# Will this change to a Trainium2 kernel pass its check?

The kernel runs 3 model parts in a row (whispd, granmoe, helium) on the 8 cores of one Trainium2 chip. It is written with Tile and Bass and kept as a source tree under src/, which a build step joins into one file. The check builds it, runs it in the instruction-level simulator with the race detector on, and compares the outputs with a reference. The source before the change passes.

## The change

~~~diff
--- a/src/pace.py
+++ b/src/pace.py
@@ -4,9 +4,9 @@
     ("wup.5", 8, (("kv.vals", 6),)),
     ("wd0.2", 8, (("cross.mix_t", 1),)),
     ("wd1.1", 8, (("mlp.part", 2),)),
-    ("wd1.3", 8, (("hand.act", 1), ("hand.dve", 1))),
+    ("wd1.3", 8, (("hand.t", 1),)),
 )
-EVEN = ("wd0.1", 6)
+EVEN = ("wd0.1", 7)
 def set(loads):
     steps, ahead, even = {name: (n, after) for name, n, after in STEPS}, loads[0].ahead, RING
     for load in loads:
--- a/src/schedule.py
+++ b/src/schedule.py
@@ -47,12 +47,12 @@
     cross_kv.turned(k, 0, index)
     cross_kv.lifted(k, 0)
     norms.first_gains(k)
+    norms.turn_in(k)
+    cross_kv.product_keys(k, 0, index)
     qkv.seed(k)
     biases.keys(k)
-    norms.turn_in(k)
+    consts.around_values(k)
     biases.keys_kept(k)
-    consts.around_values(k)
-    cross_kv.product_keys(k, 0, index)
     cross_kv.keys_copied(k, 0)
     consts.below_keys(k, 0, 4)
     cross_kv.product_values(k, 0, index)
~~~

## Review

The change edits src/pace.py and src/schedule.py. This opens src/pace.py: what do STEPS, EVEN and set do with the names wd1.3, hand.act and hand.dve, and with the number in EVEN?

~~~text
$ cat -n src/pace.py | sed -n '1,60p'
1	from src.common.stream import RING
2	STEPS = (
3	    ("wco.0", 6, ()),
4	    ("wup.5", 8, (("kv.vals", 6),)),
5	    ("wd0.2", 8, (("cross.mix_t", 1),)),
6	    ("wd1.1", 8, (("mlp.part", 2),)),
7	    ("wd1.3", 8, (("hand.act", 1), ("hand.dve", 1))),
8	)
9	EVEN = ("wd0.1", 6)
10	def set(loads):
11	    steps, ahead, even = {name: (n, after) for name, n, after in STEPS}, loads[0].ahead, RING
12	    for load in loads:
13	        ahead, after = steps.pop(load.name, (ahead, ()))
14	        even = EVEN[1] if load.name == EVEN[0] else even
15	        load.ahead, load.even, load.after = ahead, min(ahead, even), (*after, *load.after)
16	    assert not steps, steps
~~~

The file showed that STEPS sets ahead from a named load on, until the next step, and adds after-waits to the named load, and EVEN changes load.even from wd0.1 onward, capped by ahead. This opens src/common/stream.py: how do RING, ahead, even and after place and order the weight loads?

~~~text
$ cat -n src/common/stream.py | sed -n '1,80p'
1	RING = 8
2	class Load:
3	    def __init__(self, name, dst, src, after=(), ahead=RING):
4	        self.name, self.dst, self.src, self.after, self.ahead, self.even = name, dst, src, after, ahead, ahead
5	def slot(k, i):
6	    return k.sem(f"stream.{i % RING}")
7	def complete(k, engine, i):
8	    engine.wait_ge(slot(k, i), 16 * (i // RING + 1))
9	def issue(k, loads, first=0, end=None):
10	    for i, load in list(enumerate(loads))[first:end]:
11	        if load.even < load.ahead:
12	            before = i - load.even
13	            k.sp.wait_op(slot(k, before), _even_only(k, 16 * (before // RING + 1)), "sem-ge")
14	        for name, count in load.after:
15	            k.sp.wait_ge(k.sem(name), count)
16	        for before in sorted({i - load.ahead, i - RING}):
17	            if before >= 0:
18	                complete(k, k.sp, before)
19	        k.sp.dma_start(out=load.dst, in_=load.src).then_inc(slot(k, i), 16)
20	def _even_only(k, count):
21	    if not hasattr(k, "sp_counts"):
22	        k.sp_counts, k.sp_rank = {}, k.sp.partition_id()
23	    if count not in k.sp_counts:
24	        k.sp_counts[count] = k.sp.snap(count - k.sp_rank % 2 * count)
25	    return k.sp_counts[count]
26	def need(k, engine, index, name):
27	    complete(k, engine, index[name])
~~~

The file showed that sp waits on each named semaphore in load.after, then on slot completions, before a dma_start, and that even adds a wait for even cores. This asks where src/ names the hand semaphores: who increments hand.t, hand.act and hand.dve, and who waits?

~~~text
$ grep -rnE 'hand\b|"hand|hand\.' src
src/pace.py:7:    ("wd1.3", 8, (("hand.act", 1), ("hand.dve", 1))),
src/whispd/handover.py:29:    last.then_inc(k.sem("hand.pe"), 1)
src/whispd/handover.py:30:    wait(k, k.dve, ("hand.pe", 1))
src/whispd/handover.py:31:    k.dve.tensor_copy(out=t.own_t[:].rearrange("p s j -> p (s j)"), in_=k.ps[2][:, 0 : OWN * len(CHUNKS)]).then_inc(k.sem("hand.t"), 1)
src/whispd/handover.py:32:    wait(k, k.pool, ("hand.t", 1))
src/whispd/handover.py:36:        chain(k.pe, k.ps[bank][0:OWN, 0 : hi - lo], [(t.fold24[:], t.slices[:, lo:hi])], opens=True).then_inc(k.sem("hand.pe"), 1)
src/whispd/handover.py:38:    wait(k, k.act, ("hand.pe", 2))
src/whispd/handover.py:39:    k.act.copy(out=t.own[:, 0:512], in_=k.ps[3][0:OWN, :]).then_inc(k.sem("hand.act"), 1)
src/whispd/handover.py:40:    wait(k, k.dve, ("hand.pe", 3))
src/whispd/handover.py:41:    k.dve.tensor_copy(out=t.own[:, 512:768], in_=k.ps[1][0:OWN, 0:256]).then_inc(k.sem("hand.dve"), 1)
src/whispd/handover.py:43:    wait(k, k.pool, ("hand.act", 1), ("hand.dve", 1), ("moe.hid", 3))
src/granmoe/tokens.py:37:    wait(k, k.pe, ("moe.sq", 1), ("hand.act", 1))
src/granmoe/experts.py:45:    wait(k, k.pe, ("consts.dve", 9), ("hand.act", 1), ("hand.dve", 1))
~~~

The result showed hand.t incremented at src/whispd/handover.py line 31, hand.act at 39 and hand.dve at 41, with waits by pool, pe and sp. This opens the first part of src/schedule.py: in what order do the engines receive the calls that the change moves?

~~~text
$ cat -n src/schedule.py | sed -n '1,80p'
1	from src import pace
2	from src.common import consts, exchange, stream, tables, vectors, warm
3	from src.common.order import wait
4	from src.granmoe import combine, experts, fold
5	from src.granmoe import loads as granmoe_loads
6	from src.granmoe import tokens as granmoe_tokens
7	from src.helium import attend, cache, output
8	from src.helium import loads as helium_loads
9	from src.helium import qkv as helium_qkv
10	from src.helium import tokens as helium_tokens
11	from src.whispd import biases, cross_attn, cross_kv, cross_q, handover, loads, mlp, norms, out_proj, qkv, self_attn
12	NORM = 28
13	def emit(k):
14	    every = loads.weights(k) + granmoe_loads.weights(k) + helium_loads.weights(k)
15	    pace.set(every)
16	    index = {load.name: i for i, load in enumerate(every)}
17	    enter(k, every)
18	    whispd(k, index)
19	    granmoe(k, index)
20	    helium(k, index)
21	    settle(k)
22	def enter(k, every):
23	    vectors.fetch(k, k.act, "gain", loads.group(k, "gain"))
24	    stream.issue(k, every)
25	    tables.logs(k)
26	    k.locate()
27	    wait(k, k.pe, ("consts.warm", 1))
28	    warm.spin(k, 26, bank=3, on=k.t.turn_all)
29	    vectors.fetch(k, k.pool, "keys", loads.group(k, "keys"))
30	    consts.emit(k)
31	    vectors.fetch(k, k.pool, "values", loads.group(k, "values"))
32	    vectors.fetch(k, k.pool, "out", loads.below_x(k))
33	    exchange.meet(k)
34	    for name in ("cross", "mlp"):
35	        vectors.fetch(k, k.pool, name, loads.group(k, name))
36	    vectors.fetch(k, k.pool, "granmoe", granmoe_loads.vectors(k))
37	    vectors.fetch(k, k.pool, "helium", helium_loads.vectors(k))
38	def whispd(k, index):
39	    self_attention(k, index)
40	    cross_attention(k, index)
41	    feed_forward(k, index)
42	def self_attention(k, index):
43	    t = k.t
44	    wait(k, k.pe, ("consts.pool", 1), ("consts.dve", 2))
45	    norms.statistics(k, index)
46	    norms.normalize(k)
47	    cross_kv.turned(k, 0, index)
48	    cross_kv.lifted(k, 0)
49	    norms.first_gains(k)
50	    qkv.seed(k)
51	    biases.keys(k)
52	    norms.turn_in(k)
53	    biases.keys_kept(k)
54	    consts.around_values(k)
55	    cross_kv.product_keys(k, 0, index)
56	    cross_kv.keys_copied(k, 0)
57	    consts.below_keys(k, 0, 4)
58	    cross_kv.product_values(k, 0, index)
59	    cross_kv.values_copied(k, 0)
60	    qkv.queries(k, index)
61	    qkv.keys(k, index)
62	    qkv.values(k, index)
63	    self_attn.scores(k)
64	    self_attn.maxima(k)
65	    cross_kv.turned(k, 1, index)
66	    cross_kv.lifted(k, 1)
67	    consts.below_keys(k, 4, 10)
68	    warm.spin(k, 6, bank=0)
69	    self_attn.rows(k)
70	    biases.values(k)
71	    self_attn.shift(k)
72	    warm.spin(k, 5, bank=0)
73	    self_attn.mix(k)
74	    cross_kv.product_keys(k, 1, index)
75	    warm.spin(k, 8, bank=3)
76	    self_attn.turned(k)
77	    cross_kv.keys_copied(k, 1)
78	    out_proj.gather(k, "heads", t.mix_t, t.mix_all, ("self.dve", 7))
79	    source_tiles(k, index)
80	    out_proj.project(k, "heads", index, "wo", t.mix_all)
~~~

These lines showed norms.turn_in and product_keys for piece 0 moving, by the diff, ahead of qkv.seed and biases.keys; product_keys also moves ahead of consts.around_values, which turn_in already preceded. The hazards are pe order, PSUM bank sharing, semaphore counts and even pacing. This asks in src/whispd/cross_kv.py which banks and semaphores product_keys and keys_copied use.

~~~text
$ cat -n src/whispd/cross_kv.py | sed -n '1,53p'
1	from src.common import exchange
2	from src.common.matmul import chain
3	from src.common.order import wait
4	from src.common.stream import need
5	from src.common.transpose import turn
6	from src.whispd import biases
7	from src.whispd.config import E, HEADS, WIDE
8	from src.whispd.qkv import pair_and_third
9	OWN = 6
10	PIECES = ((0, 2, 0), (2, 4, 1), (4, 5, 1), (5, 6, 1))
11	ARRIVED = [2 * exchange.ACROSS * sum(n == m for _, _, m in PIECES) for n in (0, 1)]
12	KEYS = (6, 0, 6, 5, 6, 5)
13	VALUES = (0, 2, 3, 2, 3, 2)
14	def values(t, i):
15	    return t.values_c[:, i, 0 : HEADS * WIDE].rearrange("p (h e) -> p h e", h=HEADS)
16	def turned(k, i, index):
17	    t = k.t
18	    need(k, k.pe, index, f"mem.{(0, 1, 1, 3, 3, 3)[i]}")
19	    wait(k, k.pe, ("kv.mem_t", i))
20	    turn(k.pe, [(k.pb[7][:, c * 128 : c * 128 + 128], t.mem[:, i, c:768:6]) for c in range(6)], t.ident).then_inc(k.sem("kv.turned"), 1)
21	def lifted(k, i):
22	    t = k.t
23	    wait(k, k.act, ("kv.turned", i + 1), ("kv.pv", max(i - 1, 0)))
24	    k.act.copy(out=t.mem_t[:, i % 2], in_=k.pb[7][:, 0:768].rearrange("p (c r) -> p c r", c=6)).then_inc(k.sem("kv.mem_t"), 1)
25	def product_keys(k, i, index):
26	    t, ps, mem_t = k.t, k.ps[KEYS[i]], k.t.mem_t[:, i % 2]
27	    if i == 0:
28	        need(k, k.pe, index, "wck.0")
29	    wait(k, k.pe, ("kv.keys", max(2 * i - 2, 0)), ("kv.mem_t", i + 1))
30	    for n, (out, cols) in enumerate(pair_and_third(ps, 128)):
31	        last = chain(k.pe, out, [(t.wck[:, c, cols], mem_t[:, c, :]) for c in range(6)], opens=n == 0)
32	    last.then_inc(k.sem("kv.pk"), 1)
33	def product_values(k, i, index):
34	    t, mem_t = k.t, k.t.mem_t[:, i % 2]
35	    if i == 0:
36	        need(k, k.pe, index, "wcv.0")
37	    wait(k, k.pe, ("kv.vals", max(i - 1, 0)), ("kv.mem_t", i + 1))
38	    chain(k.pe, k.ps[VALUES[i]][:, 0:192], [(mem_t[:, c, :], t.wcv[:, c, :]) for c in range(6)], opens=True).then_inc(k.sem("kv.pv"), 1)
39	def keys_copied(k, i):
40	    wait(k, k.dve, ("kv.pk", i + 1), ("bias.dve", 2))
41	    biases.keys_out(k, k.t.keys_c[0:E, i], k.ps[KEYS[i]], 0, 128, k.sem("kv.keys"))
42	def values_copied(k, i):
43	    wait(k, k.act, ("kv.pv", i + 1), *((("consts.dve", 3),) if i == 0 else ()))
44	    by_head = k.ps[VALUES[i]][:, 0:192].rearrange("r (h e) -> r h e", h=HEADS)
45	    k.act.copy(out=values(k.t, i)[:, :, 0:E], in_=by_head).then_inc(k.sem("kv.vals"), 1)
46	def piece(k, n):
47	    t, (lo, hi, count) = k.t, PIECES[n]
48	    wait(k, k.pool, ("kv.keys", 2 * hi), ("kv.vals", hi))
49	    flat = lambda ap: ap.rearrange("p i h e -> p (i h e)")
50	    exchange.across_halves(k, f"kv.in{count}", [
51	        (flat(t.keys_c[0:E, OWN + lo : OWN + hi]), flat(t.keys_c[0:E, lo:hi])),
52	        tuple(t.values_c[:, a + lo : a + hi].rearrange("p i w -> p (i w)") for a in (OWN, 0)),
53	    ])
~~~

This opens src/whispd/norms.py: what do turn_in and first_gains do, on which engines, banks and semaphores?

~~~text
$ cat -n src/whispd/norms.py | sed -n '1,34p'
1	from src.common import prenorm
2	from src.common.order import wait
3	from src.common.stream import need
4	from src.whispd import config as c
5	from src.whispd.out_proj import residual
6	def _of(k, first):
7	    return k.t.gains[:, first : first + 6]
8	def _tiles(k):
9	    return [[(k.t.x[0:96, i, lo : lo + 384], lo, []) for lo in (0, 384)] for i in range(2)]
10	def statistics(k, index):
11	    need(k, k.dve, index, "x")
12	    prenorm.statistics(k, "ln_a", _tiles(k))
13	def normalize(k):
14	    prenorm.normalize(k, "ln_a", _tiles(k))
15	def first_gains(k):
16	    t = k.t
17	    k.dve.wait_ge(k.sem("vec.gain"), 32)
18	    k.dve.tensor_copy(out=t.gains[:, 0:12], in_=t.gains_in[:, 0:12]).then_inc(k.sem("gains.dve"), 1)
19	def turn_in(k):
20	    t = k.t
21	    k.dve.wait_ge(k.sem("gains.dve"), 1)
22	    k.act.wait_ge(k.sem("gains.dve"), 1)
23	    ready = [[("ln_a.dve", 8 + 2 * i), ("consts.pool", 1)] for i in range(2)]
24	    prenorm.transposed(k, "ln_a", 2, _of(k, c.GAIN_A), _of(k, c.BIAS_A), 2, t.h_t, ready)
25	def other_gains(k):
26	    wait(k, k.dve, ("vec.cross", 48), ("vec.mlp", 80))
27	    k.dve.tensor_copy(out=k.t.gains[:, 12:36], in_=k.t.gains_in[:, 12:36]).then_inc(k.sem("gains.dve"), 1)
28	    k.dve.wait_ge(k.sem("gains.dve"), 2)
29	    k.act.wait_ge(k.sem("gains.dve"), 2)
30	def before_cross(k):
31	    wait(k, k.pe, ("kv.vals", 6))
32	    prenorm.residual(k, "ln_c", residual(k, "heads"), _of(k, c.GAIN_C), _of(k, c.BIAS_C), 2, k.t.h_t[:, :, 0:96])
33	def before_mlp(k):
34	    prenorm.residual(k, "ln_m", residual(k, "heads2"), _of(k, c.GAIN_M), _of(k, c.BIAS_M), 2, k.t.h_t[:, :, 0:96])
~~~

The schedule also moves qkv.seed behind norms.turn_in. This opens src/whispd/qkv.py: which bank does seed write, and on what does it wait?

~~~text
$ cat -n src/whispd/qkv.py | sed -n '1,42p'
1	from src.common.kinds import ds
2	from src.common.matmul import chain, row
3	from src.common.order import wait
4	from src.common.prenorm import ORDER, ready
5	from src.common.stream import need
6	from src.whispd import biases
7	from src.whispd.config import B_Q, E, ROWS
8	def pair_and_third(bank, n):
9	    return ((bank[:, 0:n], slice(0, 2 * E)), (bank[0:E, n : 2 * n], slice(2 * E, 3 * E)))
10	def seed(k):
11	    wait(k, k.pe, ("vec.keys", 48))
12	    for i, (out, cols) in enumerate(pair_and_third(k.ps[4], ROWS)):
13	        row(k.pe, out, k.t.rows[0:1, B_Q + cols.start : B_Q + cols.stop], k.t.ones[0:1, 0:ROWS], opens=i == 0)
14	def queries(k, index):
15	    t, act, bank = k.t, k.sem("qkv.act"), k.ps[4]
16	    need(k, k.pe, index, "wq.0")
17	    mine = ds(k.at.pe_rows, ROWS)
18	    for out, cols in pair_and_third(bank, ROWS):
19	        for c in ORDER:
20	            if cols.start == 0:
21	                ready(k, k.pe, "ln_a", c)
22	            last = chain(k.pe, out, [(t.wq[:, c, cols], t.h_t[:, c, mine])])
23	    last.then_inc(k.sem("qkv.pe"), 1)
24	    k.act.wait_ge(k.sem("qkv.pe"), 1)
25	    k.act.copy(out=t.queries[0:E, 0:3:2, :], in_=bank[0:E, 0 : 2 * ROWS].rearrange("e (h q) -> e h q", h=2)).then_inc(act, 1)
26	    k.act.copy(out=t.queries[0:E, 1, :], in_=bank[E : 2 * E, 0:ROWS]).then_inc(act, 1)
27	def keys(k, index):
28	    t, pe = k.t, k.pe
29	    need(k, pe, index, "wk.0")
30	    for i, (out, cols) in enumerate(pair_and_third(k.ps[2], 2 * ROWS)):
31	        last = chain(pe, out, [(t.wk[:, c, cols], t.h_t[:, c, :]) for c in range(6)], opens=i == 0)
32	    last.then_inc(k.sem("qkv.pe"), 1)
33	    wait(k, k.dve, ("qkv.pe", 2), ("bias.dve", 2))
34	    biases.keys_out(k, t.keys[0:E], k.ps[2], 1, 2 * ROWS, k.sem("qkv.dve"))
35	def values(k, index):
36	    t, pe, bank = k.t, k.pe, k.ps[3]
37	    need(k, pe, index, "wv.0")
38	    for j in range(2):
39	        last = chain(pe, bank[0:ROWS, j * 192 : j * 192 + 192], [(t.h_t[:, c, j * 96 : j * 96 + 96], t.wv[:, c, :]) for c in range(6)], opens=j == 0)
40	    last.then_inc(k.sem("qkv.pe"), 1)
41	    k.act.wait_ge(k.sem("qkv.pe"), 3)
42	    k.act.copy(out=t.values[:, :, :, 0:E], in_=bank[0:ROWS, 0:384].rearrange("r (j h e) -> r j h e", j=2, h=3)).then_inc(k.sem("qkv.act"), 1)
~~~

The schedule places biases.keys after product_keys and swaps biases.keys_kept with consts.around_values. This opens src/whispd/biases.py: which engines, banks and semaphores do keys and keys_kept use?

~~~text
$ cat -n src/whispd/biases.py | sed -n '1,30p'
1	from src.common.kinds import ADD
2	from src.common.matmul import row
3	from src.common.order import wait
4	from src.whispd.config import B_CK, B_CV, B_K, B_V, E
5	def keys(k):
6	    t, bank = k.t, k.ps[5]
7	    for n, first in enumerate((B_CK, B_K)):
8	        for h in range(3):
9	            at, column = E if h == 1 else 0, 3 * n + h
10	            last = row(k.pe, bank[at : at + E, column : column + 1], t.rows[0:1, first + h * E : first + h * E + E], t.ones[0:1, 0:1], opens=column < 2)
11	    last.then_inc(k.sem("bias.pe"), 1)
12	def keys_kept(k):
13	    wait(k, k.dve, ("bias.pe", 1))
14	    by_head = k.ps[5][:, 0:6].rearrange("e (n h) -> e n h", n=2)
15	    for some, heads in ((slice(0, E), slice(0, 3, 2)), (slice(E, 2 * E), slice(1, 2))):
16	        k.dve.tensor_copy(out=k.t.k_bias[some, :, heads], in_=by_head[some, :, heads]).then_inc(k.sem("bias.dve"), 1)
17	def values(k):
18	    t, bank = k.t, k.ps[1]
19	    wait(k, k.pe, ("vec.values", 32))
20	    for n, first in enumerate((B_CV, B_V)):
21	        last = row(k.pe, bank[:, 192 * n : 192 * n + 192], t.ones[0:1, 0:128], t.rows[0:1, first : first + 192], opens=n == 0)
22	    last.then_inc(k.sem("bias.pe"), 1)
23	    wait(k, k.dve, ("bias.pe", 2))
24	    k.dve.tensor_copy(out=t.v_bias[:].rearrange("p n v -> p (n v)"), in_=bank[:, 0:384]).then_inc(k.sem("bias.dve"), 1)
25	def keys_out(k, out, bank, n, width, sem):
26	    t, dve = k.t, k.dve
27	    both = bank[0:E, 0 : 2 * width].rearrange("e (h r) -> e h r", h=2)
28	    wide = t.k_bias[0:E, n, 0:3:2].rearrange("e (h o) -> e h o", o=1).broadcast_to([E, 2, width])
29	    dve.tensor_tensor(out=out[:, 0:3:2, :], in0=both, in1=wide, op=ADD).then_inc(sem, 1)
30	    dve.tensor_scalar(out=out[:, 1, :], in0=bank[E : 2 * E, 0:width], scalar1=t.k_bias[E : 2 * E, n, 1:2], scalar2=None, op0=ADD).then_inc(sem, 1)
~~~

The files showed seed on bank 4, keys on bank 5, product_keys(0) on bank 6 and turned on bank 7. This opens src/common/prenorm.py: which banks and waits does transposed use?

~~~text
$ cat -n src/common/prenorm.py | sed -n '1,61p'
1	from src.common import warm
2	from src.common.kinds import ADD, FN, MUL, SUB
3	from src.common.order import wait
4	from src.common.transpose import turn
5	EPS = 1e-5
6	def statistics(k, name, tiles):
7	    t, d = k.t, k.sem(name + ".dve")
8	    for i, tile in enumerate(tiles):
9	        for j, (src, _, waits) in enumerate(tile):
10	            wait(k, k.dve, *waits)
11	            k.dve.bn_stats(out=t.ln_stats[:, i, j, :], in_=src).then_inc(d, 1)
12	        k.dve.wait_ge(d, 3 * i + 2)
13	        k.dve.bn_aggr(out=t.ln_mean[:, i, :], in_=t.ln_stats[:, i].rearrange("p a b -> p (a b)")).then_inc(d, 1)
14	        rstd(k, name, i)
15	def rstd(k, name, i):
16	    t, a = k.t, k.sem(name + ".act")
17	    wait(k, k.act, (name + ".dve", 3 * i + 3))
18	    k.act.activation(out=t.ln_rstd[:, i : i + 1], in_=t.ln_mean[:, i, 1:2], func=FN.Ln, bias=EPS).then_inc(a, 1)
19	    k.act.wait_ge(a, 2 * i + 1)
20	    k.act.activation(out=t.ln_rstd[:, i : i + 1], in_=t.ln_rstd[:, i : i + 1], func=FN.Exp, scale=-0.5).then_inc(a, 1)
21	def normalize(k, name, tiles):
22	    t, d = k.t, k.sem(name + ".dve")
23	    for i, tile in enumerate(tiles):
24	        k.dve.wait_ge(k.sem(name + ".act"), 2 * i + 2)
25	        for src, first, _ in tile:
26	            xn = t.xn[:, i, first : first + src.shape[-1]]
27	            k.dve.tensor_scalar(out=xn, in0=src, scalar1=t.ln_mean[:, i, 0:1], scalar2=t.ln_rstd[:, i : i + 1], op0=SUB, op1=MUL).then_inc(d, 1)
28	def normalize_banks(k, name, tile):
29	    t, d = k.t, k.sem(name + ".dve")
30	    (one, _, _), (two, first, _) = tile
31	    k.dve.wait_ge(k.sem(name + ".act"), 2)
32	    k.dve.scalar_tensor_tensor(out=t.ln_shift[:], in0=t.ln_mean[:, 0, 0:1], scalar=-1.0, in1=t.ln_rstd[:, 0:1], op0=MUL, op1=MUL).then_inc(d, 1)
33	    k.dve.tensor_scalar(out=t.xn[:, 0, 0:first], in0=one, scalar1=t.ln_mean[:, 0, 0:1], scalar2=t.ln_rstd[:, 0:1], op0=SUB, op1=MUL).then_inc(d, 1)
34	    wait(k, k.act, (name + ".dve", 4))
35	    k.act.activation(out=t.xn[:, 0, first:768], in_=two, func=FN.Identity, scale=t.ln_rstd[:, 0:1], bias=t.ln_shift[:, 0:1]).then_inc(k.sem(name + ".act"), 1)
36	def transposed(k, name, m, gain, bias, bank, out, ready_at):
37	    t, rows = k.t, 96 * m
38	    for i in range(m):
39	        if i:
40	            warm.spin(k, 3, bank=1)
41	        wait(k, k.pe, *ready_at[i])
42	        for part in (0, 1):
43	            dst = k.pb[bank + part]
44	            last = turn(k.pe, [(dst[:, c * rows + i * 96 : c * rows + i * 96 + 96], t.xn[:, i, 3 * part + c : 768 : 6]) for c in range(3)], t.ident)
45	            if i == m - 1:
46	                last.then_inc(k.sem(name + ".pe"), 1)
47	    k.dve.wait_ge(k.sem(name + ".pe"), 1)
48	    for c in range(3):
49	        src = k.pb[bank][:, c * rows : (c + 1) * rows]
50	        k.dve.tensor_scalar(out=out[:, c, :], in0=src, scalar1=gain[:, c : c + 1], scalar2=bias[:, c : c + 1], op0=MUL, op1=ADD).then_inc(k.sem(name + ".lo"), 1)
51	    k.act.wait_ge(k.sem(name + ".pe"), 2)
52	    for c in range(3, 6):
53	        src = k.pb[bank + 1][:, (c - 3) * rows : (c - 2) * rows]
54	        k.act.activation(out=out[:, c, :], in_=src, func=FN.Identity, scale=gain[:, c : c + 1], bias=bias[:, c : c + 1]).then_inc(k.sem(name + ".hi"), 1)
55	def residual(k, name, tile, gain, bias, bank, out):
56	    statistics(k, name, [tile])
57	    normalize_banks(k, name, tile)
58	    transposed(k, name, 1, gain, bias, bank, out, [[(name + ".dve", 5), (name + ".act", 3)]])
59	ORDER = (0, 3, 1, 4, 2, 5)
60	def ready(k, engine, name, c):
61	    engine.wait_ge(k.sem(name + (".lo" if c < 3 else ".hi")), c % 3 + 1)
~~~

The lines showed transposed using banks 2, 3 and spin bank 1. A further hazard: loads from wd1.3 on once proved hand.act and hand.dve to their readers. The grep had shown a wait on both at src/granmoe/experts.py line 45. This opens that file: which loads does each step need, which banks does it write, and do its waits cover hand.act and hand.dve before those banks are written?

~~~text
$ cat -n src/granmoe/experts.py | sed -n '1,74p'
1	from src.common import exchange
2	from src.common.kinds import FN, MUL, ds
3	from src.common.matmul import chain
4	from src.common.order import wait
5	from src.common.stream import need
6	from src.common.transpose import turn
7	from src.granmoe import fold, tokens
8	from src.granmoe.config import EXPERTS
9	from src.granmoe.loads import block
10	ORDERS = (tokens.ORDER, *((2, 3, 4, 5, 0, 1),) * (EXPERTS - 1))
11	def products(k, e, slots, index):
12	    t, ring, order = k.t, e % 2, ORDERS[e]
13	    seen = {(w, block(slot)) for w in ("wg", "wu") for slot in order[: order.index(slots[0])]}
14	    for slot in slots:
15	        if e == 0:
16	            wait(k, k.pe, ("mlp.act", 2), ("mlp.part", 2))
17	            tokens.ready(k, k.pe, slot)
18	        if slot == 0:
19	            wait(k, k.pe, ("moe.fd", 4 * e + 4))
20	        for w, bank, done, used in (("wg", 4, "moe.g", "moe.silu"), ("wu", 6, "moe.u", "moe.hid")):
21	            if slot == order[0] and e >= 2:
22	                wait(k, k.pe, (used, e - 1))
23	            if (w, block(slot)) not in seen:
24	                need(k, k.pe, index, f"{w}{e}.{block(slot)}")
25	                seen.add((w, block(slot)))
26	            last = k.pe.matmul(k.ps[bank + ring][:, :], lhsT=t.h_m[:, slot, 0:128], rhs=getattr(t, f"{w}{e}")[:, slot, :], start=slot == order[0], stop=slot == order[-1], skip_group_check=True)
27	            if slot == order[-1]:
28	                last.then_inc(k.sem(done), 1)
29	def hidden(k, e):
30	    t, ring = k.t, e % 2
31	    wait(k, k.act, ("moe.g", e + 1), ("moe.hid", max(e - 1, 0)), ("moe.rs", 2))
32	    k.act.activation(out=t.silu[:, ring, :], in_=k.ps[4 + ring][:, :], func=FN.Silu, scale=t.moe_rstd[:, 0:1]).then_inc(k.sem("moe.silu"), 1)
33	    wait(k, k.dve, ("moe.u", e + 1), ("moe.silu", e + 1), ("moe.t", max(e - 1, 0)), ("moe.gated", 1))
34	    k.dve.scalar_tensor_tensor(out=t.hidden[:, ring, :], in0=k.ps[6 + ring][:, :], scalar=t.gated[:, e : e + 1], in1=t.silu[:, ring, :], op0=MUL, op1=MUL).then_inc(k.sem("moe.hid"), 1)
35	def turned(k, e):
36	    t, ring = k.t, e % 2
37	    wait(k, k.pe, ("moe.hid", e + 1), ("moe.hid_t", max(e - 1, 0)))
38	    turn(k.pe, [(k.pb[2 + ring][:, 128 * c : 128 * c + 128], t.hidden[:, ring, 128 * c : 128 * c + 128]) for c in range(4)], t.ident).then_inc(k.sem("moe.t"), 1)
39	    wait(k, k.dve, ("moe.t", e + 1))
40	    if e == 0:
41	        exchange.left(k, k.dve, *((name, exchange.WITHIN) for name in ("slices", "heads", "heads2")))
42	    k.dve.tensor_copy(out=t.hidden_t[:, ring], in_=k.pb[2 + ring][:, 0:512].rearrange("f (c t) -> f c t", c=4)).then_inc(k.sem("moe.hid_t"), 1)
43	def residual(k):
44	    t = k.t
45	    wait(k, k.pe, ("consts.dve", 9), ("hand.act", 1), ("hand.dve", 1))
46	    place = t.strip[:, ds(k.at.pe_place, 128)]
47	    for out, lo, opens in ((k.ps[0][:, 0:512], 0, True), (k.ps[1][:, 0:256], 512, True), (k.ps[1][:, 256:512], 0, False)):
48	        chain(k.pe, out, [(place, t.own[:, lo : lo + out.shape[-1]])], opens)
49	def down(k, e, index):
50	    t = k.t
51	    wait(k, k.pe, ("moe.hid_t", e + 1))
52	    if e == 0:
53	        residual(k)
54	    for c in range(4):
55	        need(k, k.pe, index, f"wd{e}.{c}")
56	        for n in (0, 1):
57	            last = chain(k.pe, k.ps[n][:, :], [(t.hidden_t[:, e % 2, c, :], getattr(t, f"wd{e}")[:, c, 512 * n : 512 * n + 512])])
58	            if e == EXPERTS - 1 and c == 3:
59	                last.then_inc(k.sem("moe.y"), 1)
60	def emit(k, index):
61	    products(k, 0, ORDERS[0][:4], index)
62	    tokens.sums(k)
63	    products(k, 0, ORDERS[0][4:], index)
64	    hidden(k, 0)
65	    for e in range(1, EXPERTS):
66	        products(k, e, ORDERS[e][:4], index)
67	        turned(k, e - 1)
68	        products(k, e, ORDERS[e][4:], index)
69	        hidden(k, e)
70	        if e + 1 < EXPERTS:
71	            fold.expert(k, e + 1, index)
72	        down(k, e - 1, index)
73	    turned(k, EXPERTS - 1)
74	    down(k, EXPERTS - 1, index)
~~~

The grep had shown a wait at src/granmoe/tokens.py line 37 on hand.act but not hand.dve. This opens that file: which bank and tiles does it write behind that wait?

~~~text
$ cat -n src/granmoe/tokens.py | sed -n '1,38p'
1	from src.common import exchange
2	from src.common.kinds import FN, MUL
3	from src.common.matmul import chain
4	from src.common.order import wait
5	from src.granmoe.config import D, EPS, FACTOR
6	from src.whispd.handover import ARRIVED
7	ORDER = (0, 1, 3, 2, 4, 5)
8	def ready(k, engine, slot):
9	    wait(k, engine, ("moe.lo", max(slot, 1)) if slot < 3 else ("moe.hi", slot - 2))
10	def gain(k):
11	    wait(k, k.dve, ("vec.granmoe", 80))
12	    k.dve.tensor_copy(out=k.t.moe_gain[:], in_=k.t.moe_gain_in[:]).then_inc(k.sem("moe.gain"), 1)
13	def _by_token(ap):
14	    return ap.rearrange("p r s j -> p s r j") if len(ap.shape) == 4 else ap.rearrange("p s (r j) -> p s r j", j=24)
15	def spread(k):
16	    t = k.t
17	    came, h = _by_token(t.y0_t[:]), _by_token(t.h_m[:])
18	    exchange.landed(k, k.dve, "y0t", ARRIVED)
19	    wait(k, k.dve, ("moe.gain", 1))
20	    k.dve.tensor_copy(out=h[:, 0:2], in_=came[:, 0:2]).then_inc(k.sem("moe.lo"), 1)
21	    k.dve.tensor_scalar(out=h[:, 2], in0=came[:, 2], scalar1=t.moe_gain[:, 2:3], scalar2=None, op0=MUL).then_inc(k.sem("moe.lo"), 1)
22	    exchange.landed(k, k.act, "y0t", ARRIVED)
23	    wait(k, k.act, ("moe.gain", 1))
24	    for slot in (3, 4, 5):
25	        k.act.activation(out=h[:, slot], in_=came[:, slot], func=FN.Copy, scale=t.moe_gain[:, slot : slot + 1]).then_inc(k.sem("moe.hi"), 1)
26	def factor(k):
27	    t = k.t
28	    k.act.activation(out=_by_token(t.moe_sq[:]), in_=_by_token(t.y0_t[:]), func=FN.Square).then_inc(k.sem("moe.sq"), 1)
29	    wait(k, k.act, ("moe.ss", 1))
30	    k.act.activation(out=t.moe_rstd[:], in_=k.ps[3][:, 0:1], func=FN.Ln, scale=1.0 / D, bias=EPS).then_inc(k.sem("moe.rs"), 1)
31	    wait(k, k.act, ("moe.rs", 1))
32	    k.act.activation(out=t.moe_rstd[:], in_=t.moe_rstd[:], func=FN.Exp, scale=-0.5).then_inc(k.sem("moe.rs"), 1)
33	    wait(k, k.dve, ("moe.rs", 2))
34	    k.dve.tensor_scalar(out=t.gated[:], in0=t.gates[:], scalar1=t.moe_rstd[:, 0:1], scalar2=FACTOR, op0=MUL, op1=MUL).then_inc(k.sem("moe.gated"), 1)
35	def sums(k):
36	    t = k.t
37	    wait(k, k.pe, ("moe.sq", 1), ("hand.act", 1))
38	    chain(k.pe, k.ps[3][:, 0:1], [(t.moe_sq[:, s, 0:128], t.ones_col[:]) for s in (0, 0, 1, 1, 2, 3, 4, 5)], opens=True).then_inc(k.sem("moe.ss"), 1)
~~~

Lines showed residual waiting hand.act and hand.dve and sums waiting hand.act, so banks 1 and 3 keep their guards. This opens src/whispd/self_attn.py: does PE wait for dve before reusing bank 5, which keys_kept reads?

~~~text
$ cat -n src/whispd/self_attn.py | sed -n '1,60p'
1	from src.common import softmax
2	from src.common.kinds import ds
3	from src.common.matmul import chain
4	from src.common.order import wait
5	from src.common.transpose import turn
6	from src.whispd.config import E, HEADS, ROWS, SCALE, WIDE
7	SHIFTED = (4, 2)
8	def scores(k):
9	    t, ps, pe = k.t, k.ps, k.pe
10	    ident = t.ident[0:ROWS, 0:ROWS]
11	    wait(k, pe, ("consts.pool", 3), ("consts.dve", 3), ("qkv.act", 2), ("qkv.dve", 2))
12	    for bank, heads in ((4, (0, 1)), (2, (2,))):
13	        n = len(heads)
14	        wide = t.mask[:, ds(k.at.pe_mask, 192)].rearrange("q (o r) -> q o r", o=1).broadcast_to([ROWS, n, 192])
15	        chain(pe, ps[bank][0:ROWS, 0 : n * 192].rearrange("q (h r) -> q h r", h=n), [(ident, wide)], opens=True)
16	        for i, h in enumerate(heads):
17	            last = chain(pe, ps[bank][0:ROWS, i * 192 : i * 192 + 192], [(t.queries[:, h, :], t.keys[:, h, :])])
18	        last.then_inc(k.sem("self.pe"), 1)
19	def maxima(k):
20	    t, ps = k.t, k.ps
21	    done, dve = k.sem("self.pe"), k.sem("self.dve")
22	    k.dve.wait_ge(done, 1)
23	    softmax.negated_max(k.dve, t.neg[:, 0:2], ps[4][0:ROWS, 0:384].rearrange("q (h r) -> q h r", h=2)).then_inc(dve, 1)
24	    k.dve.wait_ge(done, 2)
25	    softmax.negated_max(k.dve, t.neg[:, 2:3], ps[2][0:ROWS, 0:192]).then_inc(dve, 1)
26	def rows(k):
27	    t, ps, pe = k.t, k.ps, k.pe
28	    done = k.sem("self.pe")
29	    wait(k, pe, ("self.dve", 2))
30	    for h in range(HEADS):
31	        last = softmax.max_row(pe, ps[5][E : E + 1, h * 96 : h * 96 + 96], t.neg[:, h : h + 1], t.ident)
32	    last.then_inc(done, 1)
33	    k.act.wait_ge(done, 3)
34	    k.act.copy(out=t.queries[E : E + 1], in_=ps[5][E : E + 1, 0:288].rearrange("e (h q) -> e h q", h=3)).then_inc(k.sem("self.act"), 1)
35	def shift(k):
36	    t, ps, pe = k.t, k.ps, k.pe
37	    done = k.sem("self.pe")
38	    strip = t.mask_t[:].rearrange("r j q -> r (j q)")
39	    for j, bank in enumerate(SHIFTED):
40	        hidden = strip[:, ds(k.at.pe_mask + 96 * j, 96)].rearrange("r (o q) -> r o q", o=1).broadcast_to([ROWS, HEADS, 96])
41	        chain(pe, ps[bank][0:ROWS, 0:288].rearrange("r (h q) -> r h q", h=3), [(t.ident[0:ROWS, 0:ROWS], hidden)], opens=True)
42	    wait(k, pe, ("self.act", 1))
43	    for j, bank in enumerate(SHIFTED):
44	        for h in range(HEADS):
45	            last = chain(pe, ps[bank][0:ROWS, h * 96 : h * 96 + 96], [(t.keys[:, h, j * 96 : j * 96 + 96], t.queries[:, h, :])])
46	        last.then_inc(done, 1)
47	        k.act.wait_ge(done, 4 + j)
48	        softmax.weights(k.act, t.probs[:, j, :], ps[bank][0:ROWS, 0:288], SCALE).then_inc(k.sem("self.act"), 1)
49	def mix(k):
50	    t, ps, pe = k.t, k.ps, k.pe
51	    done = k.sem("self.pe")
52	    wait(k, pe, ("qkv.act", 3))
53	    for j in range(2):
54	        wait(k, pe, ("self.act", 2 + j))
55	        for h in range(HEADS):
56	            last = chain(pe, ps[5][0:ROWS, h * WIDE : h * WIDE + WIDE], [(t.probs[:, j, h * 96 : h * 96 + 96], t.values[:, j, h, :])], opens=j == 0 and h == 0)
57	    last.then_inc(done, 1)
58	    wait(k, k.dve, ("self.pe", 6), ("bias.dve", 3))
59	    mixed = ps[5][0:ROWS, 0 : HEADS * WIDE].rearrange("q (h e) -> q h e", h=HEADS)
60	    softmax.divide(k.dve, t.mixed[:].rearrange("q (h e) -> q h e", h=HEADS), mixed, t.inverse[:], k.sem("self.dve"), 2, t.v_bias[0:ROWS, 1, :])
~~~

The last lines closed bank 5: rows waits self.dve 2, raised by dve behind keys_kept.

## Verdict

1. The change lets sp issue wd1.3 after hand.t instead of hand.act and hand.dve, relaxes EVEN from 6 to 7, puts turn_in and product_keys(0) before seed and biases.keys, and puts around_values before keys_kept.
2. PE order: product_keys(0) waits wck.0 and kv.mem_t 1; lifted(0) precedes turn_in on act. Neither waits for seed or keys_kept, so no cycle appears. seed still waits vec.keys 48 ahead of biases.keys.
3. Banks: turn_in uses 2 and 3 and spin bank 1, product_keys(0) bank 6, seed 4, biases.keys 5. Bank 2 is rewritten after queries waits every ln_a.lo and ln_a.hi; rows reuses bank 5 after self.dve 2, behind keys_kept on dve.
4. Counts: keys_copied still waits bias.dve 2.
5. The weightiest risk is that loads after wd1.3 no longer prove hand.act and hand.dve. residual waits both before banks 0 and 1 and own; sums waits hand.act before bank 3; line 43 of handover.py waits both.
6. EVEN 7: slot i-7 gets its next increment from load i+1, behind the wait. Odd cores already run at 8. hand.t precedes hand.dve on dve, so sp blocks no longer than before. exchange.py was not opened, a small open point. It likely passes.

Forecast: passes.

## The check

~~~text
tile_stack_whispd_granmoe_helium.py: 47 modules, 1753 lines
Relative error of output 0 in the simulator: 4.685e-03
Relative error of output 1 in the simulator: 5.387e-03
Relative error of output 2 in the simulator: 6.358e-03
1 passed
~~~

## What the pass rests on

The check passed. In the old order turn_in's dve wait on ln_a.pe came after biases.keys on PE and so covered bank 5 for keys_kept; now only bias.pe 1 seems to. This asks where the library names the race detector and uninitialized reads.

~~~text
$ grep -rnE 'RaceCondition|SemaphoreRace|uninitialized|race_detect' lib/concourse
(library or docs, not printed)
~~~

This asks in src/whispd for the lines that name ln_a or bias.pe: are there other orders from PE's biases.keys to dve's keys_kept, besides the wait in src/whispd/biases.py line 13?

~~~text
$ grep -rnE 'ln_a|bias\.pe|biases\.|\.pe"\)' src/whispd
src/whispd/cross_q.py:21:    last.then_inc(k.sem("cq.pe"), 1)
src/whispd/cross_q.py:22:    k.act.wait_ge(k.sem("cq.pe"), 1)
src/whispd/cross_kv.py:41:    biases.keys_out(k, k.t.keys_c[0:E, i], k.ps[KEYS[i]], 0, 128, k.sem("kv.keys"))
src/whispd/handover.py:29:    last.then_inc(k.sem("hand.pe"), 1)
src/whispd/handover.py:36:        chain(k.pe, k.ps[bank][0:OWN, 0 : hi - lo], [(t.fold24[:], t.slices[:, lo:hi])], opens=True).then_inc(k.sem("hand.pe"), 1)
src/whispd/biases.py:11:    last.then_inc(k.sem("bias.pe"), 1)
src/whispd/biases.py:13:    wait(k, k.dve, ("bias.pe", 1))
src/whispd/biases.py:22:    last.then_inc(k.sem("bias.pe"), 1)
src/whispd/biases.py:23:    wait(k, k.dve, ("bias.pe", 2))
src/whispd/self_attn.py:18:        last.then_inc(k.sem("self.pe"), 1)
src/whispd/self_attn.py:21:    done, dve = k.sem("self.pe"), k.sem("self.dve")
src/whispd/self_attn.py:28:    done = k.sem("self.pe")
src/whispd/self_attn.py:37:    done = k.sem("self.pe")
src/whispd/self_attn.py:51:    done = k.sem("self.pe")
src/whispd/self_attn.py:62:    t, done = k.t, k.sem("self.pe")
src/whispd/out_proj.py:27:        chain(k.pe, k.ps[bank][0:ROWS, 0 : hi - lo], [(mixed[:, j, :], w[:, j, lo:hi]) for j in range(6)]).then_inc(k.sem(name + ".pe"), 1)
src/whispd/qkv.py:21:                ready(k, k.pe, "ln_a", c)
src/whispd/qkv.py:23:    last.then_inc(k.sem("qkv.pe"), 1)
src/whispd/qkv.py:24:    k.act.wait_ge(k.sem("qkv.pe"), 1)
src/whispd/qkv.py:32:    last.then_inc(k.sem("qkv.pe"), 1)
src/whispd/qkv.py:34:    biases.keys_out(k, t.keys[0:E], k.ps[2], 1, 2 * ROWS, k.sem("qkv.dve"))
src/whispd/qkv.py:40:    last.then_inc(k.sem("qkv.pe"), 1)
src/whispd/qkv.py:41:    k.act.wait_ge(k.sem("qkv.pe"), 3)
src/whispd/norms.py:12:    prenorm.statistics(k, "ln_a", _tiles(k))
src/whispd/norms.py:14:    prenorm.normalize(k, "ln_a", _tiles(k))
src/whispd/norms.py:23:    ready = [[("ln_a.dve", 8 + 2 * i), ("consts.pool", 1)] for i in range(2)]
src/whispd/norms.py:24:    prenorm.transposed(k, "ln_a", 2, _of(k, c.GAIN_A), _of(k, c.BIAS_A), 2, t.h_t, ready)
~~~

This opens src/schedule.py lines 42 to 62 in the changed form: does keys_kept on dve come before keys_copied and behind turn_in, with biases.keys on PE behind product_keys?

~~~text
$ cat -n src/schedule.py | sed -n '42,62p'
42	def self_attention(k, index):
43	    t = k.t
44	    wait(k, k.pe, ("consts.pool", 1), ("consts.dve", 2))
45	    norms.statistics(k, index)
46	    norms.normalize(k)
47	    cross_kv.turned(k, 0, index)
48	    cross_kv.lifted(k, 0)
49	    norms.first_gains(k)
50	    norms.turn_in(k)
51	    cross_kv.product_keys(k, 0, index)
52	    qkv.seed(k)
53	    biases.keys(k)
54	    consts.around_values(k)
55	    biases.keys_kept(k)
56	    cross_kv.keys_copied(k, 0)
57	    consts.below_keys(k, 0, 4)
58	    cross_kv.product_values(k, 0, index)
59	    cross_kv.values_copied(k, 0)
60	    qkv.queries(k, index)
61	    qkv.keys(k, index)
62	    qkv.values(k, index)
~~~

The grep showed bias.pe at biases.py lines 11, 13, 22 and 23 of src/whispd, and a wait for bias.pe 1 at line 13 alone; schedule.py lines 50 to 55 put turn_in before biases.keys and keys_kept after it. Does deleting that wait alone make the kernel fail, and through which check?

Line 13 of src/whispd/biases.py makes dve wait for bias.pe 1 before keys_kept reads columns 0 to 5 of bank 5, which biases.keys writes on PE. In the old order turn_in came behind biases.keys on PE, so dve's wait for ln_a.pe 1 covered that read too. In the changed order ln_a.pe 1 comes before biases.keys, and dve waits for nothing later on PE before keys_kept. Without the wait, dve likely reads bank 5 while PE is still at product_keys or seed: an unwritten read, or a race on bank 5.

~~~diff
--- a/src/whispd/biases.py
+++ b/src/whispd/biases.py
@@ -10,7 +10,6 @@
             last = row(k.pe, bank[at : at + E, column : column + 1], t.rows[0:1, first + h * E : first + h * E + E], t.ones[0:1, 0:1], opens=column < 2)
     last.then_inc(k.sem("bias.pe"), 1)
 def keys_kept(k):
-    wait(k, k.dve, ("bias.pe", 1))
     by_head = k.ps[5][:, 0:6].rearrange("e (n h) -> e n h", n=2)
     for some, heads in ((slice(0, E), slice(0, 3, 2)), (slice(E, 2 * E), slice(1, 2))):
         k.dve.tensor_copy(out=k.t.k_bias[some, :, heads], in_=by_head[some, :, heads]).then_inc(k.sem("bias.dve"), 1)
~~~

The build likely succeeds and the run fails at the tensor_copy of keys_kept: likely an uninitialized read of bank 5 by dve, or else RaceCondition between that read and the matmuls of biases.keys.

~~~text
tile_stack_whispd_granmoe_helium.py: 47 modules, 1752 lines
E   concourse.bass_interp.WorkerRaceCondition: Worker process crashed during simulation: 1 (exit code 1), 2 (exit code 1), 3 (exit code 1), 4 (exit code 1), 5 (exit code 1), 6 (exit code 1), 7 (exit code 1), 8 (exit code 1)
E   Worker 1 raised bass_rust.PsumBankConflict: PSUM bank conflict (core 0): DVE READ(banks) and the earlier PE WRITE(banks) both use PSUM bank 5, partitions 0-31, and nothing orders them: the earlier instruction is PE instruction #67 and engine DVE is only synchronized with PE instructions through #44. Two engines may not access one 2048-byte PSUM bank within the same 32-partition quadrant at the same time, reads included and whether or not their bytes overlap (here partitions 0-63 on PE and 0-63 on DVE): the bank is one single-ported RAM per partition and the hardware does not arbitrate. On trn2 the NEFF runs to completion and NRT reports TRAINIUM_NC_ERROR_TYPE_PSUM_COLLISION (NRT_EXEC_COMPLETED_WITH_ERR, code 1004), a colliding read can return corrupted data and a colliding Activation or DVE write is mostly dropped; measured for every pairing of a PE write, an Activation read or write and a DVE read or write in one block, clean across quadrants and across banks. Order the two with a semaphore wait, or put them on different banks. (neuron-cc's scheduler fences such pairs, in a pass
E   Prior Instruction I-741 :  PE Matmult out=[dt.float32@banks_set+2565:[[4096, 64], [1, 1]]] in=[dt.bfloat16@timed_kernel/ones_96_set:[[192, 1], [1, 1]], dt.bfloat16@timed_kernel/rows_117_set+320:[[3456, 1], [1, 64]]] start_tensor_calc=False stop_tensor_calc=True tile_size=(32, 64) tile_position=(0, 0)  update:S[bias.pe]++1 layer=timed_kernel
E   Current Instruction I-744 : DVE TensorCopy out=[dt.float32@timed_kernel/k_bias_120_set:[[6, 64], [3, 2], [2, 2]]] in=[dt.float32@banks_set+2560:[[4096, 64], [3, 2], [2, 2]]]  update:S[bias.dve]++1 layer=timed_kernel
E   Prior WRITE AP: PhysicalAccessPattern(ap=[[4096, 64], [1, 1]], offset=2565, dtype=dt.float32, dynamic_ap_info=None, memref='banks', memsetref='banks_set', shape_register=None, bass_ap=None)
E   Current READ AP: PhysicalAccessPattern(ap=[[4096, 64], [3, 2], [2, 2]], offset=2560, dtype=dt.float32, dynamic_ap_info=None, memref='banks', memsetref='banks_set', shape_register=None, bass_ap=None)
E   Prior Instruction Traceback:
E     File "test_sim_stack_whispd_granmoe_helium.py", line 1161, in test_tile_stack_whispd_granmoe_helium
E       _rtest()
E     File "test_sim_stack_whispd_granmoe_helium.py", line 867, in test_tile_stack_whispd_granmoe_helium
E       _ret = tile_stack_whispd_granmoe_helium_kernel(tc, ins, outs)
E     File "src/main.py:24, in tile_stack_whispd_granmoe_helium_kernel
E       schedule__emit(k)
E     File "src/schedule.py:18, in schedule__emit
E       schedule__whispd(k, index)
E     File "src/schedule.py:39, in schedule__whispd
E       schedule__self_attention(k, index)
E     File "src/schedule.py:53, in schedule__self_attention
E       whispd_biases__keys(k)
E     File "src/whispd/biases.py:10, in whispd_biases__keys
E       last = common_matmul__row(k.pe, bank[at : at + whispd_config__E, column : column + 1], t.rows[0:1, first + h * whispd_config__E : first + h * whispd_config__E + whispd_config__E], t.ones[0:1, 0:1], opens=column < 2)
E     File "src/common/matmul.py:7, in common_matmul__row
E       return common_matmul__chain(pe, out, [(ones, bias)], opens)
E     File "src/common/matmul.py:4, in common_matmul__chain
E       last = pe.matmul(out, lhsT=lhs_t, rhs=rhs, start=opens and i == 0, stop=i == len(pairs) - 1, skip_group_check=True)
E   Current Instruction Traceback:
E     File "test_sim_stack_whispd_granmoe_helium.py", line 1161, in test_tile_stack_whispd_granmoe_helium
E       _rtest()
E     File "test_sim_stack_whispd_granmoe_helium.py", line 867, in test_tile_stack_whispd_granmoe_helium
E       _ret = tile_stack_whispd_granmoe_helium_kernel(tc, ins, outs)
E     File "src/main.py:24, in tile_stack_whispd_granmoe_helium_kernel
E       schedule__emit(k)
E     File "src/schedule.py:18, in schedule__emit
E       schedule__whispd(k, index)
E     File "src/schedule.py:39, in schedule__whispd
E       schedule__self_attention(k, index)
E     File "src/schedule.py:55, in schedule__self_attention
E       whispd_biases__keys_kept(k)
E     File "src/whispd/biases.py:15, in whispd_biases__keys_kept
E       k.dve.tensor_copy(out=k.t.k_bias[some, :, heads], in_=by_head[some, :, heads]).then_inc(k.sem("bias.dve"), 1)
E   (The other workers' errors are in this exception's `raised`, and on stderr.)
1 failed
~~~

## Why

In the changed src/schedule.py, norms.turn_in precedes biases.keys on PE, so dve's wait for ln_a.pe 1 no longer stands behind the matmuls of biases.keys into bank 5, as it did in the old order. The wait for bias.pe 1 in keys_kept (src/whispd/biases.py) still orders dve's read behind them. The changed kernel passed; without that wait it failed with PsumBankConflict on bank 5, DVE being synchronized with PE only through #44 while the matmul of biases.keys was #67. The old order was not run without the wait, and the runs do not isolate the hand.t wait, EVEN 7 or the other moves. To carry away: keys_kept read bank 5 behind bias.pe 1 in both versions that passed, and the changed order failed once that wait was removed.

Read before the verdict: src/pace.py:1-60, src/common/stream.py:1-80, src/schedule.py:1-80, src/whispd/cross_kv.py:1-53, src/whispd/norms.py:1-34, src/whispd/qkv.py:1-42, src/whispd/biases.py:1-30, src/common/prenorm.py:1-61, src/granmoe/experts.py:1-74, src/granmoe/tokens.py:1-38, src/whispd/self_attn.py:1-60.
